# Will this change to a Trainium2 kernel pass its check?

The kernel runs 3 model parts in a row (ditxl, bertb, codegen350) on the 8 cores of one Trainium2 chip. It is written with Tile and Bass and kept as a source tree under src/, which a build step joins into one file. The check builds it, runs it in the instruction-level simulator with the race detector on, and compares the outputs with a reference. The source before the change passes.

## The change

~~~diff
--- a/src/bertb/config.py
+++ b/src/bertb/config.py
@@ -9,5 +9,5 @@
 B_V, B_O, G_A, B_A, B_DOWN, G_M, B_M, B_Q, B_K = 0, 6, 12, 18, 24, 30, 36, 42, 44
 C_GA, C_BA, C_UP, C_DOWN, ROWS = 46, 54, 62, 66, 74
 BROWS, WQKV, WO = 18, 20, 23
-WUP, WDN = (26, 27, 28, 29), (30, 32, 33, 34)
+WUP, WDN = (25, 26, 27, 28), (30, 32, 33, 34)
 
--- a/src/codegen350/config.py
+++ b/src/codegen350/config.py
@@ -5,5 +5,5 @@
 EPS = 1e-5
 PIECE = 24
 GROUP = 8
-KEYS = (31, 35, 24, 25)
+KEYS = (31, 35, 24, 29)
 
--- a/src/common/attn.py
+++ b/src/common/attn.py
@@ -96,7 +96,7 @@
     dve.reciprocal(a.rec[:], o[:, :, a.e : a.e + 1]).then_inc(s.at_mix, 1)
     dve.wait_ge(s.at_mix, a.b["mix"] + 2 * h + 1)
     dve.tensor_mul(a.mix[:, :, a.e * h : a.e * h + a.e], o[:, :, : a.e], a.rec[:].to_broadcast([128, n, a.e])).then_inc(s.at_mix, 1)
-def second_half(k, a, extra={}):
+def second_half(k, a, first=None, second=None):
     n = a.n
     row(k, a, 0, 1)
     empty_row(k, a, 0, 1, k.act)
@@ -105,7 +105,6 @@
         maximum(k, a, 1, i)
         t_tile(k, a, 0, i)
         exp(k, a, 0, i)
-        extra.get(i, lambda: None)()
         if i:
             pv(k, a, 0, i - 1)
     row(k, a, 1, 0)
@@ -113,9 +112,13 @@
     pv(k, a, 0, n - 1)
     row(k, a, 1, 1)
     empty_row(k, a, 1, 1, k.dve)
+    if first:
+        first()
     for i in range(n):
         t_tile(k, a, 1, i)
         exp(k, a, 1, i)
+        if i == 1 and second:
+            second()
         if i:
             pv(k, a, 1, i - 1)
         else:
--- a/src/ditxl/heads.py
+++ b/src/ditxl/heads.py
@@ -28,6 +28,5 @@
     attn.row(k, a, 0, 0)
     attn.empty_row(k, a, 0, 0, k.act)
     pe.wait_ge(s.qv_act, 2)
-    attn.second_half(k, a, {
-        0: lambda: mod.second_sums(k, bank), 1: lambda: (mod.second_rest(k, bank), columns.second_biases(k)), 3: lambda: mod.second_rows(k, bank)})
+    attn.second_half(k, a, lambda: (mod.second_sums(k, bank), mod.second_rest(k, bank)), lambda: (columns.second_biases(k), mod.second_rows(k, bank)))
 
--- a/src/ditxl/load.py
+++ b/src/ditxl/load.py
@@ -7,11 +7,13 @@
     act.dma_start(t.d_cond[1:2, :16], g("cond")[:, 128:144]).then_inc(k.s.rows_m, 16)
     act.dma_start(t.d_rows1[:], g("b_mod")[0 : 2 * c.D].rearrange("(n p) -> n p", p=128)).then_inc(k.s.rows_1, 16)
 def short_rows(k):
-    t, g = k.t, lambda n: k.ins["ditxl_" + n].rearrange("(k p) n -> p k n", p=128)
-    for engine, x, i, n, sem in ((k.act, 3, 0, "q", k.s.w_q), (k.pool, 5, 2, "v", k.s.w_v)):
-        load = c.X[x]
-        engine.wait_ge(k.ring[load % RING], 16 * (load // RING + 1))
-        engine.dma_start(t.d_wqkv[:, i], g("w_" + n)).then_inc(sem, 16)
+    t, g, x = k.t, lambda n: k.ins["ditxl_" + n].rearrange("(k p) n -> p k n", p=128), c.X[3]
+    k.act.wait_ge(k.ring[x % RING], 16 * (x // RING + 1))
+    k.act.dma_start(t.d_wqkv[:, 0], g("w_q")).then_inc(k.s.w_q, 16)
+def late_rows(k):
+    g = k.ins["ditxl_w_v"].rearrange("(k p) n -> p k n", p=128)
+    k.pool.wait_ge(k.s.x_m1, 16)
+    k.pool.dma_start(k.t.d_wqkv[:, 2], g).then_inc(k.s.w_v, 16)
 def rows(k):
     t, sp, g = k.t, k.sp, lambda n: k.ins["ditxl_" + n]
     sp.wait_ge(k.s.su_pool, 2)
@@ -31,6 +33,7 @@
     x, wm, one = g("x").rearrange("(p j) d -> p j d", j=c.NT), g("w_mod"), 128 * c.M1
     tile = lambda j: (t.d_x[:, j, :], x[:, j, :])
     issue(k, c.X[0], [tile(0), tile(1), (t.d_wm1[:], wm[0:128, :one]), (t.d_wm1b[:], wm[128:144, :one]), tile(2), tile(3), tile(4), tile(5)])
+    k.sp.wait_ge(k.s.x_m1, 16)
     issue(k, c.WK, [(t.d_wqkv[:, 1], g("w_k").rearrange("(k p) n -> p k n", p=128))])
 def second(k):
     t, g = k.t, lambda n: k.ins["ditxl_" + n]
--- a/src/ditxl/out.py
+++ b/src/ditxl/out.py
@@ -14,6 +14,5 @@
         act.copy(t.d_out[:, u, 128 * f0 : 128 * (f0 + n)], ps[:, : 128 * n]).then_inc(s.ro_act, 1)
     h = c.HALVES[u]
     k.pool.wait_ge(s.ro_act, 2 * u + 2)
-    k.pool.wait_ge(s.x_hand_c, exchange.RECV)
     exchange.to_rank0(k, lambda r: k.y0[384 * h + c.L * r : 384 * h + c.L * (r + 1), :], t.d_out[:, u, :], (s.x_y0_0, s.x_y0_1)[u], s.sent0, s.own0)
 
--- a/src/schedule.py
+++ b/src/schedule.py
@@ -18,6 +18,7 @@
     load.short_rows(k)
     columns.first_biases(k, 6)
     mod.first(k, 7)
+    load.late_rows(k)
 def start(k):
     k.act.preload_act_table_set("exp_and_others")
     setup.constants(k)
@@ -35,18 +36,15 @@
     bqkv.columns(k, 4)
     oproj.project(k, 0), oproj.ln2_start(k, 0), oproj.ln2_end(k, 0), oproj.send_h2(k, 0)
     oproj.project(k, 1)
-    keys.turns(k, 0, (1, 2, 3))
-    keys.turned(k, k.pe, 3)
     up.up(k, 0)
     oproj.ln2_start(k, 1)
     up.up(k, 1)
-    oproj.ln2_end(k, 1)
+    oproj.ln2_end(k, 1), oproj.send_h2(k, 1)
     k.act.preload_act_table(ACT.Gelu_apprx_tanh)
     up.up(k, 2)
     bqkv.fixed(k)
     down.residual(k, 0)
     down.down(k, 0, 0, 6)
-    oproj.send_h2(k, 1)
     down.down(k, 0, 6, 9)
     down.total(k, 0, 0), bqkv.hand_over(k, 0)
     down.total(k, 0, 1), bqkv.hand_over(k, 1)
@@ -58,6 +56,9 @@
     bheads.run(k, lambda: (down.total(k, 0, 2), boproj.residual(k)))
     boproj.send_mix(k, 8)
     up.late(k, 3, 1)
+    k.pe.wait_ge(k.s.at_mix, 8)
+    keys.turns(k, 0, (0, 4, 5))
+    keys.turned(k, k.pe, 3)
     boproj.project(k)
     up.late(k, 4, 2)
     boproj.ln_start(k)
@@ -76,10 +77,10 @@
     ff.ln_start(k)
     down.down(k, 1, 0, 2)
     ff.ln_end(k)
-    down.down(k, 1, 2, 3)
     cqkv.hand_over(k)
+    k.pool.wait_ge(k.s.x_hand_c, exchange.RECV)
     out.rows(k, 0)
-    down.down(k, 1, 3, 7)
+    down.down(k, 1, 2, 7)
     rot.rotation(k, 5)
     k.pe.wait_ge(k.s.bd_act, 5)
     k.pe.wait_ge(k.s.ro_act, 1)
--- a/src/stream_order.py
+++ b/src/stream_order.py
@@ -10,17 +10,17 @@
     b.rows(k)
     b.first(k)
     g.rows(k)
-    g.keys(k, 2), g.keys(k, 3)
+    g.keys(k, 2)
     wait(s.x_mix0, RECV)
     b.up(k, 0)
     wait(s.at_pv, 2)
     wait(s.x_h2_02, RECV)
-    b.up(k, 1), b.up(k, 2)
+    b.up(k, 1)
     wait(s.x_hand1, RECV)
     wait(s.op_pe, 10)
-    b.up(k, 3), b.down(k, 0), g.keys(k, 0), b.down(k, 1)
+    b.up(k, 2), b.up(k, 3), g.keys(k, 3), b.down(k, 0), g.keys(k, 0)
     wait(s.x_bmix, RECV)
-    b.down(k, 2)
+    b.down(k, 1), b.down(k, 2)
     wait(s.rd_pe, 3)
     b.down(k, 3)
     wait(s.bo_pe, 3)
~~~

## Review

This read opens the schedule: in what order do the stages stand?

~~~text
$ cat -n src/schedule.py | sed -n '1,80p'
1	from concourse import mybir
2	from src.bertb import ff, qkv as bqkv
3	from src.bertb import heads as bheads
4	from src.bertb import oproj as boproj
5	from src.bertb import out as bout
6	from src.codegen350 import ff as cff
7	from src.codegen350 import keys, rot, scores
8	from src.codegen350 import qkv as cqkv
9	from src import stream_order as stream
10	from src.codegen350.load import COUNTS
11	from src.plan import FIRST, LOADED, SECOND, SUM
12	from src.common import exchange, setup
13	from src.common.warm import warm
14	from src.ditxl import columns, down, heads, ln1, load, mod, oproj, out, own, qkv, up
15	BF, ACT = mybir.dt.bfloat16, mybir.ActivationFunctionType
16	def first_vectors(k):
17	    mod.silu(k)
18	    load.short_rows(k)
19	    columns.first_biases(k, 6)
20	    mod.first(k, 7)
21	def start(k):
22	    k.act.preload_act_table_set("exp_and_others")
23	    setup.constants(k)
24	    load.early(k)
25	    qkv.fixed(k)
26	    mod.cond(k, 7)
27	    k.act.preload_act_table_set("natural_log_exp_and_others")
28	    ln1.ln1(k, lambda: first_vectors(k), lambda: mod.first_total(k, 7))
29	    mod.apply_first(k)
30	def ditxl(k):
31	    heads.run(k)
32	    oproj.send_mix(k)
33	    mod.second_total(k, 4)
34	    own.own_rows(k, 4)
35	    bqkv.columns(k, 4)
36	    oproj.project(k, 0), oproj.ln2_start(k, 0), oproj.ln2_end(k, 0), oproj.send_h2(k, 0)
37	    oproj.project(k, 1)
38	    keys.turns(k, 0, (1, 2, 3))
39	    keys.turned(k, k.pe, 3)
40	    up.up(k, 0)
41	    oproj.ln2_start(k, 1)
42	    up.up(k, 1)
43	    oproj.ln2_end(k, 1)
44	    k.act.preload_act_table(ACT.Gelu_apprx_tanh)
45	    up.up(k, 2)
46	    bqkv.fixed(k)
47	    down.residual(k, 0)
48	    down.down(k, 0, 0, 6)
49	    oproj.send_h2(k, 1)
50	    down.down(k, 0, 6, 9)
51	    down.total(k, 0, 0), bqkv.hand_over(k, 0)
52	    down.total(k, 0, 1), bqkv.hand_over(k, 1)
53	    for m in range(3):
54	        up.late(k, m, m + 1), up.gelu(k, 1, m, m + 1)
55	    k.act.preload_act_table_set("natural_log_exp_and_others")
56	def bertb(k):
57	    bqkv.products(k), bqkv.empty(k)
58	    bheads.run(k, lambda: (down.total(k, 0, 2), boproj.residual(k)))
59	    boproj.send_mix(k, 8)
60	    up.late(k, 3, 1)
61	    boproj.project(k)
62	    up.late(k, 4, 2)
63	    boproj.ln_start(k)
64	    k.pe.wait_ge(k.s.up_act, 8)
65	    keys.turns(k, 3, (3,))
66	    boproj.ln_end(k)
67	    k.act.preload_act_table(ACT.Gelu_apprx_tanh)
68	    up.gelu(k, 1, 3, 1), up.gelu(k, 1, 4, 2)
69	    keys.turned(k, k.pe, 4)
70	    ff.up(k), ff.residual(k)
71	    k.act.preload_act_table_set("natural_log_exp_and_others")
72	    keys.turns(k, 4, (6, 7))
73	    ff.down(k)
74	    rot.ranks(k), rot.masks(k)
75	    keys.turned(k, k.pe, 6)
76	    ff.ln_start(k)
77	    down.down(k, 1, 0, 2)
78	    ff.ln_end(k)
79	    down.down(k, 1, 2, 3)
80	    cqkv.hand_over(k)
~~~

The change moves KEYS and WUP slots. This read opens codegen350/load.py: how does keys map blocks to slots?

~~~text
$ cat -n src/codegen350/load.py | sed -n '1,80p'
1	from src.common.stream import issue
2	from src.codegen350 import config as c
3	def rows(k):
4	    t, sp, g = k.t, k.sp, lambda n: k.ins["codegen350_" + n]
5	    for dst, src in ((t.c_cs[:, 0, :], g("cos")[:, :]), (t.c_cs[:, 1, :], g("sin")[:, :]), (t.c_bdn[:], g("b_down").rearrange("(a d) -> a d", a=1))):
6	        sp.dma_start(dst, src).then_inc(k.s.rows_c, 16)
7	def piece(k, name, i, tile):
8	    src = k.ins["codegen350_" + name][c.PIECE * i : c.PIECE * (i + 1)]
9	    return tile[:], src.rearrange("b h (p two) e -> (h p) b (two e)", two=2)
10	def keys(k, i):
11	    issue(k, c.KEYS[i], [piece(k, "k_past", i, (k.t.c_k0, k.t.c_k1, k.t.c_k2, k.t.c_k3)[i])])
12	COUNTS = {"late_f": 32, "late_v": 96}
13	def qkv(k):
14	    for i, n in enumerate("qkv"):
15	        k.sp.dma_start(k.t.c_wqkv[:, i], k.ins["codegen350_w_" + n].rearrange("(k p) n -> p k n", p=128)).then_inc(k.s.late_q, 16)
16	def ff(k):
17	    for n in ("up", "down"):
18	        dst = k.t.c_wup if n == "up" else k.t.c_wdn
19	        k.sp.dma_start(dst[:], k.ins["codegen350_w_" + n].rearrange("(k p) n -> p k n", p=128)).then_inc(k.s.late_f, 16)
20	def values(k, i):
21	    k.sp.dma_start(*piece(k, "v_past", i, (k.t.c_v0, k.t.c_v1, k.t.c_v2, k.t.c_v3)[i])).then_inc(k.s.late_v, 16)
22	def out(k):
23	    src = k.ins["codegen350_w_o"].rearrange("(h e) n -> e h n", h=2)
24	    for i in range(2):
25	        k.sp.dma_start(k.t.c_wo[64 * i : 64 * i + 64], src).then_inc(k.s.late_v, 16)
~~~

In codegen350/load.py, keys loads through issue of common/stream.py. This read asks what issue waits for before a slot of the ring is used again.

~~~text
$ cat -n src/common/stream.py | sed -n '1,60p'
1	RING = 8
2	NAMES = [f"stream{i}" for i in range(RING)]
3	def issue(k, first, loads):
4	    for i, (dst, src) in enumerate(loads, first):
5	        if i >= RING:
6	            k.sp.wait_ge(k.ring[i % RING], 16 * (i // RING))
7	        k.sp.dma_start(dst, src).then_inc(k.ring[i % RING], 16)
8	def issue_by_rank(k, first, count, loads_of):
9	    for i in range(first, first + count):
10	        if i >= RING:
11	            k.sp.wait_ge(k.ring[i % RING], 16 * (i // RING))
12	    for arm in k.sp.switch_core_id(n=128):
13	        for i, (dst, src) in enumerate(loads_of(arm.logical % 8), first):
14	            k.sp.dma_start(dst, src).then_inc(k.ring[i % RING], 16)
~~~

The change moves Pool's w_v load into late_rows, behind a wait for x_m1, and puts a wait for x_m1 before w_k. This read opens ditxl/load.py: where do these loads stand, and which targets do they write?

~~~text
$ cat -n src/ditxl/load.py | sed -n '1,70p'
1	from src.common.stream import RING, issue, issue_by_rank
2	from src.ditxl import config as c
3	def early(k):
4	    t, act, g = k.t, k.act, lambda n: k.ins["ditxl_" + n]
5	    act.wait_ge(k.s.su_pool, 1)
6	    act.dma_start(t.d_cond[0:1, :], g("cond")[:, 0:128]).then_inc(k.s.rows_m, 16)
7	    act.dma_start(t.d_cond[1:2, :16], g("cond")[:, 128:144]).then_inc(k.s.rows_m, 16)
8	    act.dma_start(t.d_rows1[:], g("b_mod")[0 : 2 * c.D].rearrange("(n p) -> n p", p=128)).then_inc(k.s.rows_1, 16)
9	def short_rows(k):
10	    t, g = k.t, lambda n: k.ins["ditxl_" + n].rearrange("(k p) n -> p k n", p=128)
11	    for engine, x, i, n, sem in ((k.act, 3, 0, "q", k.s.w_q), (k.pool, 5, 2, "v", k.s.w_v)):
12	        load = c.X[x]
13	        engine.wait_ge(k.ring[load % RING], 16 * (load // RING + 1))
14	        engine.dma_start(t.d_wqkv[:, i], g("w_" + n)).then_inc(sem, 16)
15	def rows(k):
16	    t, sp, g = k.t, k.sp, lambda n: k.ins["ditxl_" + n]
17	    sp.wait_ge(k.s.su_pool, 2)
18	    r = t.d_rows
19	    whole = lambda at, v, n: sp.dma_start(r[at : at + n, :], v.rearrange("(n p) -> n p", p=128)).then_inc(k.s.rows_d, 16)
20	    for i, n in ((c.B_Q, "q"), (c.B_K, "k")):
21	        sp.dma_start(r[i : i + 2, : c.E], g("b_" + n).rearrange("(h e) -> h e", e=c.E)).then_inc(k.s.rows_d, 16)
22	    whole(c.B_MOD, g("b_mod")[2 * c.D :], 36)
23	    whole(c.B_V, g("b_v"), 9)
24	    whole(c.B_O, g("b_o"), 9)
25	    whole(c.B_DOWN, g("b_down"), 9)
26	    whole(c.B_UP, g("b_up")[0:512], 4)
27	    sp.dma_start(r[c.B_UP + 4 : c.B_UP + 5, :64], g("b_up")[512:576].rearrange("(n p) -> n p", p=64)).then_inc(k.s.rows_d, 16)
28	ROW_DMAS = 8
29	def first(k):
30	    t, g = k.t, lambda n: k.ins["ditxl_" + n]
31	    x, wm, one = g("x").rearrange("(p j) d -> p j d", j=c.NT), g("w_mod"), 128 * c.M1
32	    tile = lambda j: (t.d_x[:, j, :], x[:, j, :])
33	    issue(k, c.X[0], [tile(0), tile(1), (t.d_wm1[:], wm[0:128, :one]), (t.d_wm1b[:], wm[128:144, :one]), tile(2), tile(3), tile(4), tile(5)])
34	    issue(k, c.WK, [(t.d_wqkv[:, 1], g("w_k").rearrange("(k p) n -> p k n", p=128))])
35	def second(k):
36	    t, g = k.t, lambda n: k.ins["ditxl_" + n]
37	    kp = lambda w: w.rearrange("(k p) n -> p k n", p=128)
38	    wm, one, wo, wdn = g("w_mod"), 128 * c.M1, kp(g("w_o")), g("w_down")
39	    xr = g("x").rearrange("(h r l) d -> r h l d", h=2, r=8)
40	    issue(k, c.WO, [(t.d_wo[:, :5, :], wo[:, :5, :]), (t.d_wo[:, 5:, :], wo[:, 5:, :])])
41	    k.sp.wait_ge(k.s.md_h, 6)
42	    k.sp.wait_ge(k.s.md_ha, 3)
43	    issue(k, c.WM2, [(t.d_wm2[:], wm[0:128, one:]), (t.d_wm2b[:], wm[128:144, one:])])
44	    issue_by_rank(k, c.XO, 2, lambda r: [(t.d_xo[c.L * h : c.L * (h + 1), :], xr[r, h]) for h in range(2)])
45	    issue(k, c.WUP, [(t.d_wup[:], kp(g("w_up"))), (t.d_wdn[:, :4, :], kp(wdn[0:512, :])), (t.d_wdn[:64, 4, :], wdn[512:576, :])])
~~~

second_half in common/attn.py loses its per-step callbacks. This read asks which PSUM banks the steps in common/attn.py use and what they wait for.

~~~text
$ cat -n src/common/attn.py | sed -n '1,80p'
1	from src.common.kernel import ACT, ALU, AX
2	class Heads:
3	    def __init__(self, n, e, aug, scale, slots, o_banks, qT, kT, vA, pT, nmax, rec, mix, base):
4	        self.n, self.e, self.aug, self.scale, self.slots, self.o_banks = n, e, aug, scale, slots, o_banks
5	        self.qT, self.kT, self.vA, self.pT, self.nmax, self.rec, self.mix = qT, kT, vA, pT, nmax, rec, mix
6	        self.b = base
7	def slot(k, a, r):
8	    return k.bank(a.slots[r % 3], 2 if a.n > 4 else 1)
9	def spans(a):
10	    return [(x, min(512, 128 * a.n - x)) for x in range(0, 128 * a.n, 512)]
11	def s_tile(k, a, h, i):
12	    s, pe, n, b = k.s, k.pe, a.n, a.b
13	    if h == 0 and i >= 3:
14	        pe.wait_ge(s.at_max, b["max"] + i - 2)
15	    elif h == 1 and i == 0:
16	        pe.wait_ge(s.at_max, b["max"] + n - 1)
17	    elif h == 1 and i == 1:
18	        pe.wait_ge(s.at_row, b["row"] + 1 + (n > 4))
19	    elif h == 1:
20	        pe.wait_ge(s.at_exp, b["exp"] + i - 1)
21	    r = i if h == 0 else n + 1 + 2 * i
22	    ps = slot(k, a, r)
23	    for x, w in spans(a):
24	        last = pe.matmul(ps[:, x : x + w], a.qT[h][:, 128 * i : 128 * i + 128], a.kT[h][:, x : x + w], start=True, stop=True)
25	    last.then_inc(s.at_pe, 1)
26	def maximum(k, a, h, i):
27	    s, dve, n = k.s, k.dve, a.n
28	    r = i if h == 0 else n + 1 + 2 * i
29	    dve.wait_ge(s.at_pe, a.b["pe"] + seen(a, r))
30	    dve.reduce_max(a.nmax[:, h * n + i : h * n + i + 1], slot(k, a, r)[:, : 128 * n], axis=AX.X, negate=True).then_inc(s.at_max, 1)
31	def parts(a):
32	    return (0, 4, a.n) if a.n > 4 else (0, 0, a.n)
33	def row(k, a, h, p):
34	    s, pe, n, b = k.s, k.pe, a.n, a.b
35	    r = n if h == 0 else 3 * n + 1
36	    first, last = parts(a)[p : p + 2]
37	    if p == 0 and h == 0:
38	        pe.wait_ge(s.at_max, b["max"] + n - 2)
39	    elif p == 0:
40	        pe.wait_ge(s.at_exp, b["exp"] + n - 1)
41	    if first == last:
42	        return
43	    pe.wait_ge(s.at_max, b["max"] + n * h + last)
44	    ps = slot(k, a, r)
45	    for i in range(first, last):
46	        mm = pe.matmul(ps[a.aug : a.aug + 1, 128 * i : 128 * i + 128], a.nmax[:, h * n + i : h * n + i + 1], k.t.ident[:], start=True, stop=True)
47	    mm.then_inc(s.at_pe, 1)
48	def empty_row(k, a, h, p, engine):
49	    n = a.n
50	    r = n if h == 0 else 3 * n + 1
51	    first, last = (128 * x for x in parts(a)[p : p + 2])
52	    if first == last:
53	        return
54	    engine.wait_ge(k.s.at_pe, a.b["pe"] + seen(a, r) - 1 + (p == 1))
55	    out, ps = a.qT[h][a.aug : a.aug + 1, first:last], slot(k, a, r)[a.aug : a.aug + 1, first:last]
56	    done = engine.copy(out, ps) if engine is k.act else engine.tensor_copy(out, ps)
57	    done.then_inc(k.s.at_row, 1)
58	def seen(a, r):
59	    more = a.n > 4
60	    return r + 1 + more * ((r >= a.n) + (r >= 3 * a.n + 1))
61	def t_tile(k, a, h, i):
62	    s, pe, n, b = k.s, k.pe, a.n, a.b
63	    if i == 0:
64	        pe.wait_ge(s.at_row, b["row"] + (h + 1) * (1 + (n > 4)))
65	    if h == 0:
66	        pe.wait_ge(s.at_max, b["max"] + n + i)
67	    elif i == 1:
68	        pe.wait_ge(s.at_exp, b["exp"] + n)
69	    elif i >= 3:
70	        pe.wait_ge(s.at_exp, b["exp"] + n + i - 2)
71	    r = n + 2 + 2 * i if h == 0 else 3 * n + 2 + i
72	    ps = slot(k, a, r)
73	    for x, w in spans(a):
74	        last = pe.matmul(ps[:, x : x + w], a.kT[h][:, 128 * i : 128 * i + 128], a.qT[h][:, x : x + w], start=True, stop=True)
75	    last.then_inc(s.at_pe, 1)
76	def exp(k, a, h, i):
77	    s, act, n = k.s, k.act, a.n
78	    r = n + 2 + 2 * i if h == 0 else 3 * n + 2 + i
79	    act.wait_ge(s.at_pe, a.b["pe"] + seen(a, r))
80	    act.activation(a.pT[:, h, i, :], slot(k, a, r)[:, : 128 * n], ACT.Exp, scale=a.scale).then_inc(s.at_exp, 1)
~~~

The callbacks of the attention are handed over in ditxl/heads.py. This read asks which bank they are given and what the engines wait for there.

~~~text
$ cat -n src/ditxl/heads.py | sed -n '1,40p'
1	from src.common import attn
2	from src.ditxl import config as c
3	from src.ditxl import columns, mod, qkv
4	def heads(k):
5	    t = k.t
6	    zero = dict(pe=0, max=0, row=0, exp=0, pv=0, mix=0)
7	    return attn.Heads(c.NT, c.E, c.AUG, c.SCALE, (0, 2, 6), (4, 5), (t.d_qT0, t.d_qT1), (t.d_kT0, t.d_kT1), t.d_vA, t.d_pT, t.d_nmax, t.d_rec, t.d_mix, zero)
8	def run(k):
9	    a, s, pe = heads(k), k.s, k.pe
10	    tile = lambda i: (attn.s_tile(k, a, 0, i), attn.maximum(k, a, 0, i))
11	    bank = a.o_banks[1]
12	    qkv.tokens(k)
13	    columns.columns(k, 4)
14	    qkv.turn(k, 0)
15	    qkv.empty_turn(k, k.act, 0, 0), qkv.empty_turn(k, k.dve, 1, 0)
16	    qkv.turn(k, 1)
17	    qkv.empty_turn(k, k.act, 0, 1), qkv.empty_turn(k, k.act, 1, 1)
18	    pe.wait_ge(s.qt_dve, 1)
19	    tile(0)
20	    pe.wait_ge(s.qt_act, 2)
21	    tile(1)
22	    pe.wait_ge(s.qt_act, 3)
23	    tile(2)
24	    pe.wait_ge(s.co_dve, 1)
25	    qkv.v(k, 0)
26	    tile(3), tile(4), tile(5)
27	    qkv.v(k, 1)
28	    attn.row(k, a, 0, 0)
29	    attn.empty_row(k, a, 0, 0, k.act)
30	    pe.wait_ge(s.qv_act, 2)
31	    attn.second_half(k, a, {
32	        0: lambda: mod.second_sums(k, bank), 1: lambda: (mod.second_rest(k, bank), columns.second_biases(k)), 3: lambda: mod.second_rows(k, bank)})
~~~

Among the moved callbacks are second_sums, second_rest and second_rows of ditxl/mod.py. This read asks on which engines they run and which semaphores they increment and await.

~~~text
$ cat -n src/ditxl/mod.py | sed -n '1,80p'
1	from src.common import exchange
2	from src.common.kernel import ACT, ALU, BF
3	from src.common.setup import IDENT
4	from src.common.stream import RING
5	from src.ditxl import config as c
6	def cond(k, bank):
7	    t, s = k.t, k.s
8	    k.pe.wait_ge(s.su_pool, IDENT)
9	    k.pe.wait_ge(s.rows_m, 32)
10	    ps = k.bank(bank, dt=BF)[:, :2]
11	    k.pe.transpose(ps, t.d_cond[:], t.ident[:2, :2]).then_inc(s.md_pe, 1)
12	    k.dve.wait_ge(s.md_pe, 1)
13	    k.dve.tensor_copy(t.d_cc[:], ps).then_inc(s.md_dve, 1)
14	    k.act.wait_ge(s.md_dve, 1)
15	    k.act.activation(t.d_th[:], t.d_cc[:], ACT.Tanh, scale=0.5).then_inc(s.md_act, 1)
16	    k.dve.wait_ge(s.md_dve, 1)
17	    k.dve.tensor_scalar(t.d_half[:], t.d_cc[:], 0.5, None, ALU.mult).then_inc(s.md_dve, 1)
18	def silu(k):
19	    t, s = k.t, k.s
20	    k.dve.wait_ge(s.md_dve, 2)
21	    k.dve.wait_ge(s.md_act, 1)
22	    k.dve.scalar_tensor_tensor(t.d_silu[:], t.d_th[:], 1.0, t.d_half[:], ALU.add, ALU.mult).then_inc(s.md_dve, 1)
23	def sums(k, ps, w, blocks, load):
24	    t, s, pe = k.t, k.s, k.pe
25	    pe.wait_ge(k.ring[load % RING], 16 * (load // RING + 1))
26	    pe.wait_ge(s.md_dve, 3)
27	    for b in blocks:
28	        pe.matmul(ps[:, b : b + 1], w[:, 128 * b : 128 * b + 128], t.d_silu[:, 0:1], start=b == 0, stop=False, skip_group_check=True)
29	def rest(k, ps, w, n, load, mine, pe_at):
30	    t, s, pe, dve = k.t, k.s, k.pe, k.dve
31	    pe.wait_ge(k.ring[load % RING], 16 * (load // RING + 1))
32	    for b in range(n):
33	        last = pe.matmul(ps[:, b : b + 1], w[:, 128 * b : 128 * b + 128], t.d_silu[:16, 1:2], start=False, stop=True, skip_group_check=True)
34	    last.then_inc(s.md_pe, 1)
35	    dve.wait_ge(s.md_pe, pe_at + 1)
36	    dve.tensor_copy(mine[:], ps[:, :n]).then_inc(s.md_dve, 1)
37	def rows(k, ps, n, mine, out, pe_at, dve_at):
38	    t, s, pe, dve = k.t, k.s, k.pe, k.dve
39	    pe.wait_ge(s.md_dve, dve_at + 1)
40	    pe.wait_ge(s.su_pool, IDENT + 1)
41	    pe.matmul(ps[:n, :128], mine[:], t.ident_f[:], start=True, stop=True).then_inc(s.md_pe, 1)
42	    dve.wait_ge(s.md_pe, pe_at + 2)
43	    dve.tensor_copy(out[:], ps[:n, :128]).then_inc(s.md_dve, 1)
44	    k.pool.wait_ge(s.md_dve, dve_at + 2)
45	def total(k, bank, n, every, sem, dve_at):
46	    t, s, pe = k.t, k.s, k.pe
47	    pe.wait_ge(sem, exchange.RECV)
48	    pe.wait_ge(s.md_dve, dve_at + 2)
49	    for r in range(8):
50	        last = pe.matmul(k.bank(bank)[:, :n], every[:, r, :], t.ident_f[:n, :n], start=r == 0, stop=r == 7)
51	    last.then_inc(s.md_pe, 1)
52	def first(k, bank):
53	    t, ps = k.t, k.bank(bank)
54	    sums(k, ps, t.d_wm1, range(c.M1), c.WM1)
55	    rest(k, ps, t.d_wm1b, c.M1, c.WM1 + 1, t.d_m1, 1)
56	    rows(k, ps, c.M1, t.d_m1, t.d_m1r, 1, 3)
57	    exchange.gather(k, t.d_m1a[:], t.d_m1r[:], k.s.x_m1, "R b f -> S b R f")
58	def first_total(k, bank):
59	    t, s, dve = k.t, k.s, k.dve
60	    total(k, bank, c.M1, t.d_m1a, s.x_m1, 3)
61	    ps = k.bank(bank)
62	    dve.wait_ge(s.md_pe, 4)
63	    dve.wait_ge(s.b1_dve, 1)
64	    dve.tensor_add(t.d_sh1[:], ps[:, 0:9], t.d_b1[:, 0:9]).then_inc(s.md_dve, 1)
65	    dve.tensor_add(t.d_sc1[:], ps[:, 9:18], t.d_b1[:, 9:18]).then_inc(s.md_dve, 1)
66	def apply_first(k):
67	    t, s, dve, act = k.t, k.s, k.dve, k.act
68	    dve.wait_ge(s.md_dve, 7)
69	    dve.wait_ge(s.ln_ev, c.NT)
70	    act.wait_ge(s.md_dve, 7)
71	    act.wait_ge(s.ln_ev, c.NT)
72	    for j in range(c.KC):
73	        sc, sh = t.d_sc1[:, j : j + 1], t.d_sh1[:, j : j + 1]
74	        if j % 3 == 2:
75	            act.activation(t.d_hT[:, j, :], t.d_xT[:, j, :], ACT.Identity, bias=sh, scale=sc).then_inc(s.md_ha, 1)
76	        else:
77	            dve.tensor_scalar(t.d_hT[:, j, :], t.d_xT[:, j, :], sc, sh, ALU.mult, ALU.add).then_inc(s.md_h, 1)
78	def second_sums(k, bank):
79	    sums(k, k.bank(bank), k.t.d_wm2, range(c.M2), c.WM2)
80	def second_rest(k, bank):
~~~

In ditxl/mod.py, total awaits x_m1 at exchange.RECV while the change awaits 16. This read asks what RECV is.

~~~text
$ cat -n src/common/exchange.py | sed -n '1,80p'
1	from concourse.replica_groups import CoreAddress, get_dma_mask_from_physical, logical_to_physical_core_id
2	RECV = 16
3	SENT = 16
4	TO0 = 4
5	def gather(k, every, mine, sem, pattern, sent=None):
6	    k.pool.remote_dma_broadcast_einops(every, mine, sem, sent or k.s.sent, repeat=pattern)
7	def scatter(k, every, mine, sem, pattern, sent=None):
8	    k.pool.remote_dma_broadcast_einops(every, mine, sem, sent or k.s.sent, rearrange=pattern)
9	def to_rank0(k, dst_of, src, sem, sent, own):
10	    for arm in k.pool.switch_core_id(n=128):
11	        rank = arm.logical % 8
12	        if rank == 0:
13	            k.pool.dma_start(dst_of(0), src).then_inc(own, 16)
14	            continue
15	        here = logical_to_physical_core_id(arm.logical)
16	        there = logical_to_physical_core_id(arm.logical - rank)
17	        mask, engines = get_dma_mask_from_physical(here, there), 0
18	        for bit in range(16):
19	            if mask >> bit & 1 and bin(engines).count("1") < TO0:
20	                engines |= 1 << bit
21	        peer = CoreAddress.from_physical(there)
22	        k.pool.remote_dma(dst_of(rank), src, sem, sent, peer.pnc, peer.rid, engines)
23	def wait_rank0(engine, sems, sends, sent, own):
24	    for arm in engine.switch_core_id(n=128):
25	        if arm.logical % 8:
26	            engine.wait_ge(sent, sends * TO0)
27	            continue
28	        engine.wait_ge(own, 16 * sends)
29	        for sem in sems:
30	            engine.wait_ge(sem, 7 * TO0)
~~~

second_sums in ditxl/mod.py uses the bank handed in, and the print of common/attn.py ended at line 80, before second_half. This read asks where pv and the rest of second_half use o_banks.

~~~text
$ cat -n src/common/attn.py | sed -n '80,135p'
80	    act.activation(a.pT[:, h, i, :], slot(k, a, r)[:, : 128 * n], ACT.Exp, scale=a.scale).then_inc(s.at_exp, 1)
81	def pv(k, a, h, i):
82	    s, pe, n = k.s, k.pe, a.n
83	    pe.wait_ge(s.at_exp, a.b["exp"] + h * n + i + 1)
84	    w = a.e + 1
85	    o = k.bank(a.o_banks[h])
86	    for j in range(n):
87	        last = pe.matmul(o[:, w * j : w * j + w], a.pT[:, h, i, 128 * j : 128 * j + 128], a.vA[:, i, h, :w], start=i == 0 and j == 0, stop=i == n - 1, skip_group_check=True)
88	    if i == n - 1:
89	        last.then_inc(s.at_pv, 1)
90	def finish(k, a, h):
91	    s, dve, n, w = k.s, k.dve, a.n, a.e + 1
92	    o = k.bank(a.o_banks[h])[:, : n * w].rearrange("p (j w) -> p j w", w=w)
93	    dve.wait_ge(s.at_pv, a.b["pv"] + h + 1)
94	    if h == 1:
95	        dve.wait_ge(s.at_mix, a.b["mix"] + 2)
96	    dve.reciprocal(a.rec[:], o[:, :, a.e : a.e + 1]).then_inc(s.at_mix, 1)
97	    dve.wait_ge(s.at_mix, a.b["mix"] + 2 * h + 1)
98	    dve.tensor_mul(a.mix[:, :, a.e * h : a.e * h + a.e], o[:, :, : a.e], a.rec[:].to_broadcast([128, n, a.e])).then_inc(s.at_mix, 1)
99	def second_half(k, a, extra={}):
100	    n = a.n
101	    row(k, a, 0, 1)
102	    empty_row(k, a, 0, 1, k.act)
103	    for i in range(n):
104	        s_tile(k, a, 1, i)
105	        maximum(k, a, 1, i)
106	        t_tile(k, a, 0, i)
107	        exp(k, a, 0, i)
108	        extra.get(i, lambda: None)()
109	        if i:
110	            pv(k, a, 0, i - 1)
111	    row(k, a, 1, 0)
112	    empty_row(k, a, 1, 0, k.dve)
113	    pv(k, a, 0, n - 1)
114	    row(k, a, 1, 1)
115	    empty_row(k, a, 1, 1, k.dve)
116	    for i in range(n):
117	        t_tile(k, a, 1, i)
118	        exp(k, a, 1, i)
119	        if i:
120	            pv(k, a, 1, i - 1)
121	        else:
122	            finish(k, a, 0)
123	    pv(k, a, 1, n - 1)
124	    finish(k, a, 1)
~~~

The print of ditxl/mod.py ended at second_rest. This read asks for the md_pe and md_dve counts of second_rest and second_rows.

~~~text
$ cat -n src/ditxl/mod.py | sed -n '78,120p'
78	def second_sums(k, bank):
79	    sums(k, k.bank(bank), k.t.d_wm2, range(c.M2), c.WM2)
80	def second_rest(k, bank):
81	    rest(k, k.bank(bank), k.t.d_wm2b, c.M2, c.WM2 + 1, k.t.d_m2, 4)
82	def second_rows(k, bank):
83	    t = k.t
84	    rows(k, k.bank(bank), c.M2, t.d_m2, t.d_m2r, 4, 7)
85	    exchange.gather(k, t.d_m2a[:], t.d_m2r[:], k.s.x_m2, "R b f -> S b R f")
86	def second_total(k, bank):
87	    t, s, dve = k.t, k.s, k.dve
88	    k.pe.wait_ge(s.at_mix, 2)
89	    total(k, bank, c.M2, t.d_m2a, s.x_m2, 7)
90	    b = t.d_cols
91	    dve.wait_ge(s.md_pe, 7)
92	    dve.wait_ge(s.co_dve, 3)
93	    dve.tensor_add(t.d_mod[:].rearrange("p m f -> p (m f)"), k.bank(bank)[:, : c.M2], t.d_bm[:]).then_inc(s.md_dve, 1)
94	    dve.wait_ge(s.md_dve, 10)
95	    dve.tensor_mul(t.d_mbo[:], t.d_mod[:, 0, :], b[:, c.B_O : c.B_O + 9]).then_inc(s.md_dve, 1)
96	    dve.tensor_mul(t.d_mbd[:], t.d_mod[:, 3, :], b[:, c.B_DOWN : c.B_DOWN + 9]).then_inc(s.md_dve, 1)
~~~

In common/attn.py, pv(k, a, 1, 0) awaits at_exp, while second_rows in ditxl/mod.py has DVE read the same bank 5. This read asks whether the engines in common/kernel.py add waits of their own.

~~~text
$ cat -n src/common/kernel.py | sed -n '1,80p'
1	from types import SimpleNamespace
2	from concourse import mybir
3	from src.common.arena import BANK, place_all
4	from src.common.stream import NAMES as STREAM
5	BF, F32 = mybir.dt.bfloat16, mybir.dt.float32
6	ALU, ACT, AX = mybir.AluOpType, mybir.ActivationFunctionType, mybir.AxisListType
7	class Kernel:
8	    def __init__(self, tc, ins, outs, sems, plan, psum):
9	        nc = tc.nc
10	        self.tc, self.nc, self.ins, self.outs = tc, nc, ins, outs
11	        self.pe, self.act, self.dve, self.pool, self.sp = nc.tensor, nc.scalar, nc.vector, nc.gpsimd, nc.sync
12	        self.s = SimpleNamespace(**{n: tc.alloc_semaphore(n) for n in sems})
13	        self.t = place_all(nc, plan)
14	        self.psum = psum
15	        self.ring = [getattr(self.s, n) for n in STREAM]
16	    def bank(self, b, n=1, dt=F32):
17	        v = self.psum[:, b * BANK : (b + n) * BANK]
18	        return v if dt == F32 else v.bitcast(dt)
~~~

The second vectors count on md_dve and md_pe. This search asks which lines of src/ await or increment md_dve, md_pe and at_exp.

~~~text
$ grep -rnE 's\.md_dve|s\.md_pe|at_exp' src
src/ditxl/mod.py:11:    k.pe.transpose(ps, t.d_cond[:], t.ident[:2, :2]).then_inc(s.md_pe, 1)
src/ditxl/mod.py:12:    k.dve.wait_ge(s.md_pe, 1)
src/ditxl/mod.py:13:    k.dve.tensor_copy(t.d_cc[:], ps).then_inc(s.md_dve, 1)
src/ditxl/mod.py:14:    k.act.wait_ge(s.md_dve, 1)
src/ditxl/mod.py:16:    k.dve.wait_ge(s.md_dve, 1)
src/ditxl/mod.py:17:    k.dve.tensor_scalar(t.d_half[:], t.d_cc[:], 0.5, None, ALU.mult).then_inc(s.md_dve, 1)
src/ditxl/mod.py:20:    k.dve.wait_ge(s.md_dve, 2)
src/ditxl/mod.py:22:    k.dve.scalar_tensor_tensor(t.d_silu[:], t.d_th[:], 1.0, t.d_half[:], ALU.add, ALU.mult).then_inc(s.md_dve, 1)
src/ditxl/mod.py:26:    pe.wait_ge(s.md_dve, 3)
src/ditxl/mod.py:34:    last.then_inc(s.md_pe, 1)
src/ditxl/mod.py:35:    dve.wait_ge(s.md_pe, pe_at + 1)
src/ditxl/mod.py:36:    dve.tensor_copy(mine[:], ps[:, :n]).then_inc(s.md_dve, 1)
src/ditxl/mod.py:39:    pe.wait_ge(s.md_dve, dve_at + 1)
src/ditxl/mod.py:41:    pe.matmul(ps[:n, :128], mine[:], t.ident_f[:], start=True, stop=True).then_inc(s.md_pe, 1)
src/ditxl/mod.py:42:    dve.wait_ge(s.md_pe, pe_at + 2)
src/ditxl/mod.py:43:    dve.tensor_copy(out[:], ps[:n, :128]).then_inc(s.md_dve, 1)
src/ditxl/mod.py:44:    k.pool.wait_ge(s.md_dve, dve_at + 2)
src/ditxl/mod.py:48:    pe.wait_ge(s.md_dve, dve_at + 2)
src/ditxl/mod.py:51:    last.then_inc(s.md_pe, 1)
src/ditxl/mod.py:62:    dve.wait_ge(s.md_pe, 4)
src/ditxl/mod.py:64:    dve.tensor_add(t.d_sh1[:], ps[:, 0:9], t.d_b1[:, 0:9]).then_inc(s.md_dve, 1)
src/ditxl/mod.py:65:    dve.tensor_add(t.d_sc1[:], ps[:, 9:18], t.d_b1[:, 9:18]).then_inc(s.md_dve, 1)
src/ditxl/mod.py:68:    dve.wait_ge(s.md_dve, 7)
src/ditxl/mod.py:70:    act.wait_ge(s.md_dve, 7)
src/ditxl/mod.py:91:    dve.wait_ge(s.md_pe, 7)
src/ditxl/mod.py:93:    dve.tensor_add(t.d_mod[:].rearrange("p m f -> p (m f)"), k.bank(bank)[:, : c.M2], t.d_bm[:]).then_inc(s.md_dve, 1)
src/ditxl/mod.py:94:    dve.wait_ge(s.md_dve, 10)
src/ditxl/mod.py:95:    dve.tensor_mul(t.d_mbo[:], t.d_mod[:, 0, :], b[:, c.B_O : c.B_O + 9]).then_inc(s.md_dve, 1)
src/ditxl/mod.py:96:    dve.tensor_mul(t.d_mbd[:], t.d_mod[:, 3, :], b[:, c.B_DOWN : c.B_DOWN + 9]).then_inc(s.md_dve, 1)
src/ditxl/own.py:6:    pe.wait_ge(s.md_dve, 10)
src/ditxl/own.py:13:    dve.wait_ge(s.md_dve, 12)
src/common/attn.py:20:        pe.wait_ge(s.at_exp, b["exp"] + i - 1)
src/common/attn.py:40:        pe.wait_ge(s.at_exp, b["exp"] + n - 1)
src/common/attn.py:68:        pe.wait_ge(s.at_exp, b["exp"] + n)
src/common/attn.py:70:        pe.wait_ge(s.at_exp, b["exp"] + n + i - 2)
src/common/attn.py:80:    act.activation(a.pT[:, h, i, :], slot(k, a, r)[:, : 128 * n], ACT.Exp, scale=a.scale).then_inc(s.at_exp, 1)
src/common/attn.py:83:    pe.wait_ge(s.at_exp, a.b["exp"] + h * n + i + 1)
src/common/sems.py:14:NAMES = ["su_pool", "su_fix", "enda", "got0", "end", "got1", "end2", "late_q", "late_f", "late_v", "sent", "sent_h2", "sent_ff", "sent0", "own0", "sent1", "own1", "at_pe", "at_max", "at_row", "at_exp", "at_pv", "at_mix", *DITXL, *BERTB, *CODEGEN350, *STREAM]
~~~

The grep shows md_dve awaited on PE in mod.py lines 26, 39 and 48 and in own.py line 6; attn.py line 83 awaits at_exp alone, so no line there orders pv of head 1 after DVE's read. What does the check report for the changed kernel?

## Verdict

1. The change moves second_rows from step 3 of the head 0 loop to step 1 of the head 1 loop. Its bank is o_banks[1], bank 5 (heads.py 7, 11), which pv of head 1 also writes.
2. In second_rows PE writes bank 5 (mod.py 41) and DVE copies it to d_m2r, incrementing md_dve (43). Directly after, PE issues pv(1, 0), which starts bank 5 anew behind at_exp alone (attn.py 83-87); ACT increments at_exp (80).
3. Before, DVE made this copy ahead of its empty_row of head 1; t_tile(1, 0) awaits at_row (attn.py 64), which ordered the copy before pv(1, 0). Now both empty rows precede the copy, and finish(0) stands ahead of it on DVE. The later PE wait for md_dve (mod.py 48) comes too late, and kernel.py adds no waits.
4. x_m1: RECV is 16 (exchange.py 2), and mod.first sends it without w_k or w_v, so no cycle shows.
5. Ring: issue awaits the previous load of a slot (stream.py 6); 25 to 29 stay distinct.
6. Step 3 weighs most: an unordered overwrite during a read.

Forecast: data race.

## The check

~~~text
tile_stack_ditxl_bertb_codegen350.py: 43 modules, 1812 lines
E   concourse.bass_interp.WorkerRaceCondition: Worker process crashed during simulation: 1 (exit code 1), 2 (exit code 1), 3 (exit code 1), 4 (exit code 1), 5 (exit code 1), 6 (exit code 1), 7 (exit code 1), 8 (exit code 1)
E   Worker 1 raised bass_rust.PsumBankConflict: PSUM bank conflict (core 0): DVE READ(banks) and the earlier PE WRITE(banks) both use PSUM bank 5, partitions 0-31, and nothing orders them: the earlier instruction is PE instruction #413 and engine DVE is only synchronized with PE instructions through #407. Two engines may not access one 2048-byte PSUM bank within the same 32-partition quadrant at the same time, reads included and whether or not their bytes overlap (here partitions 0-127 on PE and 0-35 on DVE): the bank is one single-ported RAM per partition and the hardware does not arbitrate. On trn2 the NEFF runs to completion and NRT reports TRAINIUM_NC_ERROR_TYPE_PSUM_COLLISION (NRT_EXEC_COMPLETED_WITH_ERR, code 1004), a colliding read can return corrupted data and a colliding Activation or DVE write is mostly dropped; measured for every pairing of a PE write, an Activation read or write and a DVE read or write in one block, clean across quadrants and across banks. Order the two with a semaphore wait, or put them on different banks. (neuron-cc's scheduler fences such pairs, in a p
E   Prior Instruction I-2255 :  PE Matmult out=[dt.float32@banks_set+2925:[[4096, 128], [1, 73]]] in=[dt.bfloat16@timed_kernel/d_vA_152_set+73:[[876, 128], [1, 73]], dt.bfloat16@timed_kernel/d_pT_139_set+5248:[[9216, 128], [1, 128]]] start_tensor_calc=False stop_tensor_calc=False tile_size=(128, 128) tile_position=(0, 0)  layer=timed_kernel
E   Current Instruction I-2246 : DVE TensorCopy wait:S[md_pe]>=6 out=[dt.float32@timed_kernel/d_m2r_114_set:[[128, 36], [1, 128]]] in=[dt.float32@banks_set+2560:[[4096, 36], [1, 128]]]  update:S[md_dve]++1 layer=timed_kernel
E   Prior WRITE AP: PhysicalAccessPattern(ap=[[4096, 128], [1, 73]], offset=2925, dtype=dt.float32, dynamic_ap_info=None, memref='banks', memsetref='banks_set', shape_register=None, bass_ap=None)
E   Current READ AP: PhysicalAccessPattern(ap=[[4096, 36], [1, 128]], offset=2560, dtype=dt.float32, dynamic_ap_info=None, memref='banks', memsetref='banks_set', shape_register=None, bass_ap=None)
E   Prior Instruction Traceback:
E     File "test_sim_stack_ditxl_bertb_codegen350.py", line 1161, in test_tile_stack_ditxl_bertb_codegen350
E       _rtest()
E     File "test_sim_stack_ditxl_bertb_codegen350.py", line 867, in test_tile_stack_ditxl_bertb_codegen350
E       _ret = tile_stack_ditxl_bertb_codegen350_kernel(tc, ins, outs)
E     File "src/main.py:27, in tile_stack_ditxl_bertb_codegen350_kernel
E       schedule__program(k)
E     File "src/schedule.py:131, in schedule__program
E       schedule__ditxl(k)
E     File "src/schedule.py:32, in schedule__ditxl
E       ditxl_heads__run(k)
E     File "src/ditxl/heads.py:31, in ditxl_heads__run
E       common_attn__second_half(k, a, lambda: (ditxl_mod__second_sums(k, bank), ditxl_mod__second_rest(k, bank)), lambda: (ditxl_columns__second_biases(k), ditxl_mod__second_rows(k, bank)))
E     File "src/common/attn.py:123, in common_attn__second_half
E       common_attn__pv(k, a, 1, i - 1)
E     File "src/common/attn.py:87, in common_attn__pv
E       last = pe.matmul(o[:, w * j : w * j + w], a.pT[:, h, i, 128 * j : 128 * j + 128], a.vA[:, i, h, :w], start=i == 0 and j == 0, stop=i == n - 1, skip_group_check=True)
E   Current Instruction Traceback:
E     File "test_sim_stack_ditxl_bertb_codegen350.py", line 1161, in test_tile_stack_ditxl_bertb_codegen350
E       _rtest()
E     File "test_sim_stack_ditxl_bertb_codegen350.py", line 867, in test_tile_stack_ditxl_bertb_codegen350
E       _ret = tile_stack_ditxl_bertb_codegen350_kernel(tc, ins, outs)
E     File "src/main.py:27, in tile_stack_ditxl_bertb_codegen350_kernel
E       schedule__program(k)
E     File "src/schedule.py:131, in schedule__program
E       schedule__ditxl(k)
E     File "src/schedule.py:32, in schedule__ditxl
E       ditxl_heads__run(k)
E     File "src/ditxl/heads.py:31, in ditxl_heads__run
E       common_attn__second_half(k, a, lambda: (ditxl_mod__second_sums(k, bank), ditxl_mod__second_rest(k, bank)), lambda: (ditxl_columns__second_biases(k), ditxl_mod__second_rows(k, bank)))
E     File "src/common/attn.py:121, in common_attn__second_half
E       second()
E     File "src/ditxl/heads.py:31, in <lambda>
E       common_attn__second_half(k, a, lambda: (ditxl_mod__second_sums(k, bank), ditxl_mod__second_rest(k, bank)), lambda: (ditxl_columns__second_biases(k), ditxl_mod__second_rows(k, bank)))
...
E       ditxl_mod__rows(k, k.bank(bank), ditxl_config__M2, t.d_m2, t.d_m2r, 4, 7)
E     File "src/ditxl/mod.py:43, in ditxl_mod__rows
E       dve.tensor_copy(out[:], ps[:n, :128]).then_inc(s.md_dve, 1)
E   (The other workers' errors are in this exception's `raised`, and on stderr.)
1 failed
~~~

## Finding the cause

The check answered with a PSUM conflict in bank 5 between the pv matmul of attn.py line 87 and the DVE copy of mod.py line 43. Does a PE wait for that copy, placed after second_rows, cure it, and does any other fault of the change show?

The message names bank 5: DVE's copy to d_m2r in rows (mod.py 43), which waits for md_pe at 6, against PE's matmul of pv for head 1 (attn.py 87, called at 123). The change calls second_rows at step 1 of the head 1 loop, directly before pv(1, 0). That pv awaits only at_exp, which ACT increments. DVE's copy has stood behind finish of head 0 since the move, so PE may start bank 5 anew before DVE has read the 36 rows. Before the change, the copy preceded DVE's empty_row of head 1, and t_tile(1, 0) awaits at_row. The copy raises md_dve to 9, by the wait for dve_at + 2 with dve_at 7 (mod.py 44, 84). A PE wait for md_dve at 9 before that pv would order the two. The cause is the moved callback in heads.py line 31.

~~~diff
--- a/src/ditxl/heads.py
+++ b/src/ditxl/heads.py
@@ -28,5 +28,5 @@
     attn.row(k, a, 0, 0)
     attn.empty_row(k, a, 0, 0, k.act)
     pe.wait_ge(s.qv_act, 2)
-    attn.second_half(k, a, lambda: (mod.second_sums(k, bank), mod.second_rest(k, bank)), lambda: (columns.second_biases(k), mod.second_rows(k, bank)))
+    attn.second_half(k, a, lambda: (mod.second_sums(k, bank), mod.second_rest(k, bank)), lambda: (columns.second_biases(k), mod.second_rows(k, bank), pe.wait_ge(s.md_dve, 9)))
 
~~~

The conflict in bank 5 should disappear: the awaited copy depends on the PE matmul ahead of the wait and on finish of head 0, so no cycle should arise. The check likely passes. The least certain part is the moved key turns in banks 0, 4 and 5, since bertb/qkv.py was not read.

~~~text
tile_stack_ditxl_bertb_codegen350.py: 43 modules, 1812 lines
Relative error of output 0 in the simulator: 2.491e-03
Relative error of output 1 in the simulator: 5.698e-03
Relative error of output 2 in the simulator: 7.306e-03
1 passed
~~~

## Why

The change moves mod.second_rows to step 1 of the head 1 loop in common/attn.py, just before pv(k, a, 1, 0). Both use PSUM bank 5: DVE copies from it to d_m2r (mod.py line 43), and PE's pv writes it (attn.py line 87) after waiting for at_exp, which ACT increments. Before the change, DVE's empty_row copies of head 1 followed that copy and incremented at_row, which t_tile of head 1 awaited; now they precede it. The first run stopped with a PsumBankConflict naming these two instructions. Adding only pe.wait_ge(s.md_dve, 9) after second_rows made the check pass.

Here bank 5 failed when no wait put pv of head 1 after DVE's d_m2r copy, and held when PE, before that pv, awaited a count that DVE raised at or after the copy.

Read before the verdict: src/schedule.py:1-80, src/codegen350/load.py:1-80, src/common/stream.py:1-60, src/ditxl/load.py:1-70, src/common/attn.py:1-80, src/ditxl/heads.py:1-40, src/ditxl/mod.py:1-80, src/common/exchange.py:1-80, src/common/attn.py:80-135, src/ditxl/mod.py:78-120, src/common/kernel.py:1-80.
